# Will this change to a Trainium2 kernel pass its check?

The kernel runs 3 model parts in a row (starcoder3, gmlpb, pe) on the 8 cores of one Trainium2 chip. It is written with Tile and Bass and kept as a source tree under src/, which a build step joins into one file. The check builds it, runs it in the instruction-level simulator with the race detector on, and compares the outputs with a reference. The source before the change passes.

## The change

~~~diff
--- a/src/gmlp/enter.py
+++ b/src/gmlp/enter.py
@@ -44,7 +44,7 @@
             pe.wait(s.m["ghT"], s.m["win", b, side])
             for k in range(4):
                 for h in (0, 1):
-                    last = pe.e.matmul(ps[64 * h : 64 * h + 64, :256], lhsT=s.ghT[:, k], rhs=s.win[b][:, k, c + 256 * h : c + 256 * h + 256], start=False, stop=k == 3)
+                    last = pe.e.matmul(ps[64 * h : 64 * h + 64, :256], lhsT=s.ghT[:, k], rhs=s.win[b][:, c // 256 + h, k], start=False, stop=k == 3)
             act.wait(pe.mark(last), *s.m.get("uv_free", []))
             for h in (0, 1):
                 g = act.mark(act.e.activation(s.uv[to, 512 * j + 256 * h : 512 * j + 256 * h + 256], ps[64 * h : 64 * h + 64, :256], ACT.Gelu_apprx_tanh))
--- a/src/gmlp/gate.py
+++ b/src/gmlp/gate.py
@@ -58,7 +58,7 @@
     for k in range(12):
         pe.wait(thirds[k // 4])
         for h in (0, 1):
-            last = pe.e.matmul(ps[64 * h : 64 * h + 64, :256], lhsT=s.gpT[:, k], rhs=s.wout[b][:, k, 256 * h : 256 * h + 256], start=False, stop=k == 11)
+            last = pe.e.matmul(ps[64 * h : 64 * h + 64, :256], lhsT=s.gpT[:, k], rhs=s.wout[b][:, h, k], start=False, stop=k == 11)
     done = pe.mark(last)
     dve.wait(done)
     act.wait(done)
--- a/src/gmlp/order.py
+++ b/src/gmlp/order.py
@@ -7,39 +7,37 @@
     x, ready = s.y0[:64, :512], list(s.m["y0", 0])
     for b in (0, 1):
         enter.norm_in(s, b, x, ready)
-        if b == 0:
-            down.send(s, 0, 4, 1)
         fill(s, 11)
         enter.turn(s, b, ring)
         enter.seed(s, b, big)
         fill(s, 2)
         enter.project(s, b, big)
         if b == 0:
-            plan.load_win1(s, 1, (0, 1), [s.m["sv"], (s.pe, s.pe.n)])
-            down.own(s, 0, range(4, 5), s.down_ring, s.act)
+            plan.load_win(s, 1, 1, (0, 1), [s.m["sv"], (s.pe, s.pe.n)])
         else:
             down.settle(s)
-            down.send(s, 1, after=s.m["sv"])
-        fill(s, 8)
+            down.send(s, 0, 4, 1, after=s.m["sv"])
+            eplan.load(s, ("w_k", "w_q"), [s.m["sv"], s.m["wu_over"]])
+        fill(s, 7)
         pos.turn(s, b, ring)
-        fill(s, 8)
+        fill(s, 2)
         gate.mix(s, b, big)
         if b == 0:
-            plan.load_win1(s, 1, (2, 3), [s.m["gate"]])
-            plan.load_win1(s, 0, range(4), ())
+            plan.load_win(s, 1, 1, (2, 3), [s.m["gate"]])
+            plan.load_win(s, 1, 0, range(4), ())
             plan.load_rest1(s)
-            down.send_rows(s, 0, [s.m["gate"]])
+            eplan.load_bias(s)
         else:
-            down.send(s, 2, after=s.m["gate"])
+            down.own(s, 0, range(4, 5), s.down_ring, s.act)
         gate.seed(s, b, big, x, ready)
-        fill(s, 15)
+        fill(s, 12 - 2 * b)
         out = (s.gX, s.y1)[b]
         ready = gate.leave(s, b, s.banks.ring(1, 2, 3), out)
         x = out
-    eplan.load(s, ("w_up",), [s.m["gate"]])
+    eplan.load(s, ("w_v", "w_o"), [s.m["gate"]])
     gate.send(s, ready)
     down.settle(s)
-    eplan.load(s, ("w_down",), [s.m["all1", 0]])
+    eplan.load(s, ("w_up", "w_down"), [s.m["all1", 0]])
     eplan.load_scale(s, s.els, "ls_a", None)
     eplan.load_scale(s, s.elm, "ls_m", None)
     s.m["block1_over"] = [(s.pe, s.pe.n), (s.dve, s.dve.n), (s.act, s.act.n)]
--- a/src/gmlp/plan.py
+++ b/src/gmlp/plan.py
@@ -2,10 +2,13 @@
 from src.common.plan import region
 from src.gmlp.config import N
 def place(s):
-    s.win = [region(s, "F").take(f"win{b}", [128, 4, 3072]) for b in (0, 1)]
-    s.wout = [region(s, "C", 6144).take("wout0", [128, 12, 512]), region(s, "E", 15360).take("wout1", [128, 12, 512])]
+    s.win = [region(s, "F").take(f"win{b}", [128, 12, 4, 256]) for b in (0, 1)]
+    s.wout = [x.take(f"wout{b}", [128, 2, 12, 256]) for b, x in enumerate((region(s, "C", 6144), region(s, "E", 15360)))]
     d = region(s, "D")
     s.wpos_raw = d.take("wpos_raw", [128, 4, 512])
+    s.gs = [d.take(f"gs{b}", [128, 192]) for b in (0, 1)]
+    s.bs = [d.take(f"bs{b}", [128, 192]) for b in (0, 1)]
+    s.rows_a = d.take("rows_a", [128, 1024])
     old = region(s, "G", s.xown_byte)
     s.posT = [old.take(f"posT{b}", [128, 4, 512]) for b in (0, 1)]
     s.gX = d.take("gX", [64, 512])
@@ -13,34 +16,34 @@
     s.uv = d.take("uv", [128, 1536])
     s.sv, s.mixed = d.take("sv", [128, 4, 192]), d.take("mixed", [128, 4, 192])
     s.gate, s.gpT = d.take("gate", [64, 8, 192]), d.take("gpT", [128, 12, 64])
-    s.gs = [d.take(f"gs{b}", [128, 192]) for b in (0, 1)]
-    s.bs = [d.take(f"bs{b}", [128, 192]) for b in (0, 1)]
-    s.rows_a, s.rows_c = d.take("rows_a", [128, 1024]), region(s, "D", 28672).take("rows_c", [128, 1024])
-    s.y1 = region(s, "D", 27648).take("y1", [64, 512])
     s.gsm = d.take("gsm", [128, 48], F32)
+    d.at_ = max(d.at_, d.first + 20 * 1024)
+    s.rows_c, s.y1 = d.take("rows_c", [128, 1024]), d.take("y1", [64, 512])
+    assert d.at_ <= d.first + 24 * 1024
     s.bin_rows, s.bout_rows = [s.rows_a, s.rows_c], [s.rows_a[96:97, :512], s.rows_a[96:97, 512:]]
 def load_first(s, after):
     st, ins = s.stream, s.ins
-    s.m["win", 0, 0] = s.m["win", 0, 1] = st.slices(s.win[0], rows(ins[N + "w_in0"]), 1, after)
-    s.m["wout", 0] = st.slices(s.wout[0], rows(ins[N + "w_out0"]), 6)
+    s.sp.wait(*after)
+    for side in (1, 0):
+        load_win(s, 0, side, range(4), ())
+    for b in (0, 1):
+        s.m["wout", b] = [st.load(s.wout[b][:, h], rows(ins[N + f"w_out{b}"])[:, :, 256 * h : 256 * h + 256]) for h in (0, 1)]
 def _rows(s, out, b):
     return [s.stream.load(out[32 * i : 32 * i + 1, :], b[i * 1024 : (i + 1) * 1024].unsqueeze(0)) for i in range(3)]
-def load_second(s, up_over, quiet):
+def load_second(s, after):
     st, ins = s.stream, s.ins
-    s.sp.wait(*up_over)
+    s.sp.wait(*after)
     s.m["bin", 0] = _rows(s, s.rows_a, ins[N + "b_in0"])
-    s.sp.wait(*quiet)
     s.m["wpos", 0] = st.load(s.wpos_raw, rows(ins[N + "w_pos0"]))
     s.m["bout"] = [st.load(s.bout_rows[b], ins[N + f"b_out{b}"].unsqueeze(0)) for b in (0, 1)]
     s.m["gsbs"] = []
     for b in (0, 1):
         s.m["gsbs"] += [st.load(s.gs[b], ins[N + f"g_s{b}"].partition_broadcast(128)), st.load(s.bs[b], ins[N + f"b_s{b}"].partition_broadcast(128))]
-    s.m["wout", 1] = st.slices(s.wout[1], rows(ins[N + "w_out1"]), 6)
-def load_win1(s, side, ks, after):
+def load_win(s, b, side, ks, after):
     s.sp.wait(*after)
-    w, c = rows(s.ins[N + "w_in1"]), slice(1536 * side, 1536 * side + 1536)
+    w = rows(s.ins[N + f"w_in{b}"]).rearrange("p k (c f) -> p k c f", f=256)
     for k in ks:
-        s.m.setdefault(("win", 1, side), []).append(s.stream.load(s.win[1][:, k : k + 1, c], w[:, k : k + 1, c]))
+        s.m.setdefault(("win", b, side), []).append(s.stream.load(s.win[b][:, 6 * side : 6 * side + 6, k], w[:, k, 6 * side : 6 * side + 6]))
 def load_rest1(s):
     s.m["bin", 1] = _rows(s, s.rows_c, s.ins[N + "b_in1"])
     s.m["wpos", 1] = s.stream.load(s.wpos_raw, rows(s.ins[N + "w_pos1"]), s.m["pos_turned", 0])
--- a/src/gmlp/pos.py
+++ b/src/gmlp/pos.py
@@ -10,7 +10,7 @@
             last = pe.e.transpose(half(ps)[:, r * 128 : (r + 1) * 128], s.wpos_raw[:, p, r * 128 : (r + 1) * 128], s.c["ident"])
         done = pe.mark(last)
         reads.append(done)
-        clock.wait(done, s.m["residual_sent"], s.m["h_read"], s.m["folded", 0])
+        clock.wait(done, s.m["residual_sent"], s.m["h_read"], s.m["folded", 0, 0] if b else None)
         out, src = s.posT[b][:, :, p * 128 : (p + 1) * 128], half(ps)[:, :512].rearrange("p (r q) -> p r q", r=4)
         mark = clock.mark(clock.e.copy(out, src) if clock is s.act else clock.e.tensor_copy(out, src))
         ring.give(i, mark)
--- a/src/pe/mlp.py
+++ b/src/pe/mlp.py
@@ -7,7 +7,7 @@
         b, ps = ring.take(pe)
         pe.wait(s.m["e", "w_up"], s.m["eh2"])
         for k in range(8):
-            last = pe.e.matmul(ps[:, :T], lhsT=s.ew["w_up"][:, k, m * 128 : (m + 1) * 128], rhs=s.eh2[:, k], start=k == 0, stop=k == 7)
+            last = pe.e.matmul(ps[:, :T], lhsT=s.ew["w_up"][:, m, k], rhs=s.eh2[:, k], start=k == 0, stop=k == 7)
         blocks.append((b, ps[:, :T], pe.mark(last)))
     rstd, shift = s.espread[:, 0], s.espread[:, 1]
     dve.wait(*s.m["spread"], s.m["egw"])
@@ -29,7 +29,7 @@
             b, ps = ring.take(pe)
             pe.wait(s.m["e", "w_down"], s.m["ehid"])
             for k in range(4):
-                last = pe.e.matmul(ps, lhsT=s.ehid[:, k, t * 128 : (t + 1) * 128], rhs=s.ew["w_down"][:, k, j * 512 : (j + 1) * 512], start=k == 0, stop=k == 3)
+                last = pe.e.matmul(ps, lhsT=s.ehid[:, k, t * 128 : (t + 1) * 128], rhs=s.ew["w_down"][:, 2 * j : 2 * j + 2, k], start=k == 0, stop=k == 3)
             done = pe.mark(last)
             clock = s.dve if t % 2 else s.act
             clock.wait(done, *s.m["block1_over"])
--- a/src/pe/order.py
+++ b/src/pe/order.py
@@ -5,26 +5,26 @@
 from src.star.order import fill
 def run(s):
     B = s.banks.ring
-    own = lambda j, ring=s.down_ring, clock=s.act: down.own(s, j, range(5), ring, clock)
+    own = lambda j, ring: down.own(s, j, range(5), ring, s.act)
     consts.build_late(s)
     s.preload(ACT.Exp)
     qkv.tables(s, B(1, 2))
     fill(s, 31)
-    own(1)
     enter.own_columns(s, s.pid["pool"])
     plan.store_y1(s)
-    down.send(s, 3, after=s.m["all1", 0])
+    down.settle(s)
+    down.send(s, 1, after=s.m["all1", 0])
+    down.send_rows(s, 0)
+    down.send(s, 2)
     enter.normalise(s, [B(i) for i in (1, 2, 3, 4)])
-    down.send(s, 4)
     fill(s, 5)
     big, small = B(1, 2), B(3, 4)
-    sr, tr, mr = B(0, 7), B(3, 4), B(1)
+    sr, tr, mr = B(0, 2), B(3, 4), B(1)
     k, q = qkv.block(s, "w_k", big), qkv.block(s, "w_q", big)
     qkv.evacuate(s, "w_k", k, big, small)
     v = qkv.block(s, "w_v", big)
     qkv.evacuate(s, "w_q", q, big, small)
     qkv.evacuate(s, "w_v", v, big, small)
-    s.down_ring = B(5, 6, 2)
     for u in range(9):
         if u < 6:
             attend.scores(s, u, sr)
@@ -34,31 +34,40 @@
             attend.finish(s, u - 1)
         if u == 1:
             qkv.turn_v(s, small)
+        if u == 6:
+            down.settle(s)
+            down.send(s, 3)
         if u in (5, 8):
             attend.product(s, (u - 5) // 3, mr)
         if 2 <= u < 8:
             attend.turn(s, u - 2, tr)
     attend.send(s)
     s.preload(ACT.Gelu_apprx_tanh)
-    fill(s, 99)
-    down.settle(s)
-    own_ring, out_ring = B(0, 5), B(1, 2)
+    own_ring, out_ring = B(0, 1), B(2, 3)
+    own(1, own_ring)
     own(2, own_ring)
-    down.send_rows(s, 1, [s.m["emixall"]])
-    down.send(s, 5)
-    own(3, own_ring)
+    fill(s, 4)
     out.weight_sums(s, B(4))
     for t in range(3):
         out.tile(s, t, out_ring)
     out.send_stats(s)
-    out.send_x2(s, B(3))
-    own(4, own_ring)
-    out.statistics(s, [B(6), B(7)])
-    down.send_rows(s, 2, [s.m["eh2"]])
+    out.send_x2(s, B(4))
+    fill(s, 19)
+    out.statistics(s, [B(3), B(4)])
+    fill(s, 6)
+    down.settle(s)
+    down.send_rows(s, 1, [s.m["eh2"]])
+    down.send(s, 4)
+    own(3, own_ring)
+    fill(s, 99)
+    down.settle(s)
+    down.send(s, 5)
     mlp.up(s, B(1, 2, 3, 4))
     out.send_residual(s)
+    own(4, own_ring)
+    down.send_rows(s, 2)
+    mlp.down(s, B(4, 5, 6, 7))
     own(5, own_ring)
     down.send_rows(s, 3)
-    mlp.down(s, B(4, 5, 6, 7))
     mlp.own(s, B(1, 2))
 
--- a/src/pe/out.py
+++ b/src/pe/out.py
@@ -10,7 +10,7 @@
     pe.e.matmul(o, lhsT=s.c["ones"][0:1, :], rhs=s.ebo, start=True, stop=False)
     pe.wait(s.m["emixall"])
     for k in range(8):
-        last = pe.e.matmul(o, lhsT=s.emixall[:, k, t * 128 : (t + 1) * 128], rhs=s.ew["w_o"][:, k], start=False, stop=k == 7)
+        last = pe.e.matmul(o, lhsT=s.emixall[:, k, t * 128 : (t + 1) * 128], rhs=s.ew["w_o"][:, 0, k], start=False, stop=k == 7)
     done = pe.mark(last)
     slot, d = s.ehn.take(dve)
     dve.wait(done, s.m["els_a"], s.m["exown"])
@@ -45,7 +45,7 @@
     pe.wait(ready, s.m["e", "w_up"])
     for m in range(4):
         for k in range(8):
-            last = pe.e.matmul(ps[:, 2 * m : 2 * m + 2], lhsT=s.ew["w_up"][:, k, m * 128 : (m + 1) * 128], rhs=s.egb[:, k], start=k == 0, stop=k == 7)
+            last = pe.e.matmul(ps[:, 2 * m : 2 * m + 2], lhsT=s.ew["w_up"][:, m, k], rhs=s.egb[:, k], start=k == 0, stop=k == 7)
     done = pe.mark(last)
     dve.wait(done)
     dve.wait(dve.mark(dve.e.tensor_copy(s.egw, ps[:, :8].rearrange("p (m v) -> p m v", m=4))))
--- a/src/pe/plan.py
+++ b/src/pe/plan.py
@@ -5,7 +5,7 @@
 from src.pe.config import N, T, D, TILES
 def place(s):
     f, a, c, d = region(s, "F"), region(s, "A"), region(s, "C", 6144), region(s, "D")
-    s.ew = {n: a.take("e" + n, [128, k, m]) for n, k, m in (("w_k", 8, 128), ("w_q", 8, 128), ("w_v", 8, 128), ("w_o", 8, 128), ("w_up", 8, 512), ("w_down", 4, D))}
+    s.ew = {n: a.take("e" + n, sh) for n, sh in (("w_k", [128, 1, 8, 128]), ("w_q", [128, 1, 8, 128]), ("w_v", [128, 1, 8, 128]), ("w_o", [128, 1, 8, 128]), ("w_up", [128, 4, 8, 128]), ("w_down", [128, 4, 4, 256]))}
     s.all1 = c.take("all1", [128, 4, 512])
     s.emixall = c.take("emixall", [128, 8, T])
     s.els = c.take("els", [128, 128])
@@ -31,7 +31,7 @@
     s.elm = region(s, "E", 28672).take("elm", [48, D])
     s.ebo = region(s, "F", 24 * 1024 + 1536).take("ebo", [1, 128])
     s.all2 = [s.nc.dram_tensor(f"all2_{h}", [T, 512], s.y2.dtype) for h in range(2)]
-    s.out1 = s.nc.dram_tensor("out1", [512, 512], s.y2.dtype)
+    s.out1 = s.nc.dram_tensor("out1", [2, 512, 256], s.y2.dtype)
     g = region(s, "G", 2304, 4864)
     s.ecos, s.esin = g.take("ecos", [128, T]), g.take("esin", [128, T])
     s.eraw = [g.take(f"eraw{i}", [128, TILES, 32]) for i in range(2)]
@@ -47,13 +47,18 @@
     st, ins = s.stream, s.ins
     s.m["etab"] = [st.load(r, ins[N + n].rearrange("(p t) w -> p t w", p=128), after) for n, r in zip(("cos", "sin"), s.eraw)]
     s.m["ebo"] = st.load(s.ebo, ins[N + "b_o"].unsqueeze(0))
-    s.m["ebd"] = st.load(s.rows_c[96:97, :], ins[N + "b_down"].unsqueeze(0))
+def load_bias(s):
+    s.m["ebd"] = s.stream.load(s.rows_c[96:97, :], s.ins[N + "b_down"].unsqueeze(0))
 def load(s, names, after):
     s.sp.wait(*after)
     for n in names:
-        s.m["e", n] = s.stream.slices(s.ew[n], rows(s.ins[N + n]), 8)
+        w, src = s.ew[n], rows(s.ins[N + n])
+        f = w.shape[3]
+        s.m["e", n] = [s.stream.load(w[:, c], src[:, :, f * c : f * c + f]) for c in range(w.shape[1])]
 def load_scale(s, out, name, after):
     s.m["e" + name] = s.stream.load(out, s.ins[N + name].partition_broadcast(out.shape[0]), [after])
 def store_y1(s):
-    s.m["out1"] = s.stream.load(s.out1[:, :].rearrange("(i p) f -> p i f", p=128), s.all1, [s.m["all1", 0], s.m["all1", 3]])
+    ready = [s.m["all1", 0], s.m["all1", 3]]
+    for c in range(2):
+        s.m["out1"] = s.stream.load(s.out1[c].rearrange("(i p) f -> p i f", p=128), s.all1[:, :, 256 * c : 256 * c + 256], ready)
 
--- a/src/pe/qkv.py
+++ b/src/pe/qkv.py
@@ -11,7 +11,7 @@
     pe.wait(s.m["e", name])
     for k in (0, 4, 2, 6, 1, 5, 3, 7):
         pe.wait(s.m["ehT"][k])
-        last = pe.e.matmul(ps[:, :T], lhsT=s.ew[name][:, k], rhs=s.ehT[:, k], start=k == 0, stop=k == 7)
+        last = pe.e.matmul(ps[:, :T], lhsT=s.ew[name][:, 0, k], rhs=s.ehT[:, k], start=k == 0, stop=k == 7)
     return i, ps, pe.mark(last)
 def evacuate(s, name, acc, ring, rot_ring):
     i, ps, ready = acc
--- a/src/schedule.py
+++ b/src/schedule.py
@@ -50,9 +50,8 @@
 def finish(s, done):
     s.pool.wait(*s.exchange.last)
     s.pool.mark(s.pool.e.nop())
-    shown = {"out1": s.out1[:, :]}
-    for name, tensors in (("all0", s.all0), ("all2", s.all2)):
-        shown |= {(name, i): t[:, :] for i, t in enumerate(tensors)}
+    shown = {"out1": s.out1[:, :, :]}
+    shown |= {("all0", i): t[:, :, :] for i, t in enumerate(s.all0)} | {("all2", i): t[:, :] for i, t in enumerate(s.all2)}
     for key, t in shown.items():
         count, n = s.m[key]
         done[count.sem, n] = [t]
@@ -61,10 +60,12 @@
         done[e.sem, e.n] = []
     done[s.act.sem, s.act.n] = rest + [b[:] for b in s.arena.banks]
 def store(nc, s, outs):
+    by_columns = lambda t: t.rearrange("c t f -> t c f")
     for r, (f, n) in enumerate(down.ROWS):
-        nc.sync.dma_start(out=outs[0][:, f * 512 : (f + n) * 512], in_=s.all0[r][:, :])
+        out = outs[0][:, f * 512 : (f + n) * 512]
+        nc.sync.dma_start(out=out.rearrange("t (c f) -> t c f", f=256), in_=by_columns(s.all0[r][:, :, :]))
         if r == 0:
-            nc.sync.dma_start(out=outs[1], in_=s.out1[:, :])
+            nc.sync.dma_start(out=outs[1].rearrange("t (c f) -> t c f", f=256), in_=by_columns(s.out1[:, :, :]))
     for h in range(2):
         nc.sync.dma_start(out=outs[2][:, 512 * h : 512 * h + 512], in_=s.all2[h][:, :])
 
--- a/src/star/config.py
+++ b/src/star/config.py
@@ -4,5 +4,5 @@
 SCALE = 0.088388348
 A, B = (0, 384), (384, 256)
 PASSES = (A, B)
-CHUNKS = ((0, 2), (2, 3))
+CHUNKS = ((0, 2), (2, 2), (4, 1))
 
--- a/src/star/down.py
+++ b/src/star/down.py
@@ -6,18 +6,21 @@
 ROWS = ((0, 1), (1, 2), (3, 2), (5, 1))
 def place(s):
     b = region(s, "B")
-    s.wd = [b.take(f"wd{j}", [128, 6, 512]) for j in range(6)]
+    s.wd = [b.take(f"wd{j}", [128, 2, 6, 256]) for j in range(6)]
     s.bd80 = region(s, "E").take("bd80", [80, D])
     s.part = [region(s, "E", 5120 * (j % SLOTS)).take(f"part{j}", [128, TILES, 512]) for j in range(6)]
-    s.got = [region(s, "G", s.xown_byte).take("got0", [128, TILES, 512])]
+    s.got = [region(s, "G", s.xown_byte + 4096).take("got0", [128, TILES, 512])]
     s.got += [region(s, "B", 6144 * (j - 1)).take(f"got{j}", [128, TILES, 512]) for j in range(1, 5)]
     s.got += [region(s, "D", 14336).take("got5", [128, TILES, 512])]
     s.y0 = region(s, "C").take("y0", [80, D])
-    s.all0 = [s.nc.dram_tensor(f"all0_{r}", [640, 512 * n], s.y0.dtype) for r, (_, n) in enumerate(ROWS)]
-def load(s, after):
+    s.all0 = [s.nc.dram_tensor(f"all0_{r}", [2 * n, 640, 256], s.y0.dtype) for r, (_, n) in enumerate(ROWS)]
+def load(s, blocks, after):
+    s.sp.wait(*after)
+    for j in blocks:
+        c = 512 * j
+        s.m["wd", j] = [s.stream.load(s.wd[j][:, h], rows(s.ins[N + "w_down"])[:, :, c + 256 * h : c + 256 * h + 256]) for h in range(2)]
+def load_bias(s, after):
     s.m["bd80"] = s.stream.load(s.bd80, s.ins[N + "b_down"].partition_broadcast(80), after)
-    w = rows(s.ins[N + "w_down"])
-    s.m["wd"] = [s.stream.load(s.wd[j], w[:, :, 512 * j : 512 * j + 512]) for j in range(6)]
 def send_residual(s):
     s.m["x2s"] = s.exchange.scatter("x2", s.x2s, s.x2, "R (S p) i f -> S (i p) R f", [s.m["x2", t] for t in range(TILES)])
     s.m["residual_sent"] = s.exchange.read
@@ -29,11 +32,11 @@
     pe = s.pe
     c = next(i for i, (f, n) in enumerate(CHUNKS) if f <= t < f + n)
     b, ps = ring.take(pe)
-    pe.wait(s.m["hid", c], s.m["wd"][j])
+    pe.wait(s.m["hid", c], s.m["wd", j])
     for k in range(6):
         if k:
             yield
-        last = pe.e.matmul(ps, lhsT=s.hid[:, k, t * 128 : (t + 1) * 128], rhs=s.wd[j][:, k], start=k == 0, stop=k == 5)
+        last = pe.e.matmul(ps, lhsT=s.hid[:, k, t * 128 : (t + 1) * 128], rhs=s.wd[j][:, :, k], start=k == 0, stop=k == 5)
     done = pe.mark(last)
     def empty():
         over = (s.m["mixall_read"], s.m.get("x2b"), s.m["part_sent", j - SLOTS] if j >= SLOTS else None)
@@ -64,11 +67,11 @@
     out, src = s.y0[first:rows, js], ps[first:]
     done = clock.mark(clock.e.copy(out, src) if clock is s.act else clock.e.tensor_copy(out, src))
     ring.give(b, done)
-    s.m["folded", j] = mark
+    s.m["folded", j, tiles[0]] = mark
     s.m["y0", j] = [*s.m.get(("y0", j), []), done]
 def send_rows(s, r, after=()):
     f, w = ROWS[r]
-    out = s.all0[r][:, :].rearrange("(i s p) f -> s i p f", s=8, p=16)
+    out = s.all0[r][:, :, :].rearrange("c (i s p) f -> s i p c f", s=8, p=16)
     ready = [*(m for j in range(f, f + w) for m in s.m["y0", j]), *after]
     s.m["all0", r] = s.exchange.to_root(f"y0_{r}", lambda rank: [(out[rank], s.y0[:, f * 512 : (f + w) * 512])], ready)
 
--- a/src/star/order.py
+++ b/src/star/order.py
@@ -107,6 +107,8 @@
     wo = B(0, 1)
     for _ in range(5):
         next(s.attention)
+    kv_over = [*(s.m["acc", 1, j] for j in range(3)), s.m["vT", 1], s.m["kv_read", 1], s.m["rows_gone"]]
+    s.sp.wait(*kv_over)
     for t in range(5):
         for third, _ in enumerate(out.tile(s, t, wo)):
             next(s.attention, None)
@@ -115,45 +117,50 @@
         norm2.send_stats(s, t)
         if t:
             norm2.normalise(s, t - 1)
+        if t < 4:
+            down.load(s, [t], [s.m["mixall", t]])
     s.preload(ACT.Gelu_apprx_tanh)
     s.m["mixall_read"] = [(s.pe, s.pe.n)]
     attention_over = [(s.pe, s.pe.n), (s.dve, s.dve.n), (s.act, s.act.n), (s.pool, s.pool.n), *s.m["mix_read"]]
+    down.load_bias(s, s.m["mixall_read"])
+    down.load(s, [4], ())
     ring = B(2, 3, 4)
-    up.block(s, 0, 0, ring)
-    norm2.turn(s, 2, s.flip_ring)
-    norm2.normalise(s, 4)
-    up.block(s, 0, 1, ring)
-    norm2.turn(s, 3, s.flip_ring)
-    up.block(s, 0, 2, ring)
-    norm2.turn(s, 4, s.flip_ring)
-    down.send_residual(s)
-    for m in range(3, 6):
-        up.block(s, 0, m, ring)
-    down.load(s, [s.m["h2", 4], *s.m["mixall_read"], *(s.m["acc", 1, j] for j in range(3)), s.m["vT", 1], s.m["kv_read", 1]])
-    gplan.load_first(s, attention_over)
-    down.add_bias(s)
     s.down_ring = B(5, 6, 7, 0)
     for m in range(6):
-        up.block(s, 1, m, ring)
-        if m == 4:
-            for t in range(2):
-                _partial(s, t)
+        _whole(s, up.block(s, 0, m, ring))
+        if m < 3:
+            norm2.turn(s, 2 + m, s.flip_ring)
+        if m == 0:
+            norm2.normalise(s, 4)
+        if m == 2:
+            down.send_residual(s)
+    up0_over = [(s.pe, s.pe.n)]
+    down.load(s, [5], [s.m["h2", 4]])
+    gplan.load_first(s, attention_over)
+    gplan.load_second(s, up0_over)
+    eplan.load_early(s, [(s.act, s.act.n)])
+    down.add_bias(s)
+    for m in range(6):
+        _whole(s, up.block(s, 1, m, ring))
+        if m == 1:
+            for t in (0, 1):
+                _whole(s, down.partial(s, 0, t, s.down_ring, (s.dve, s.act)[t]))
             down.send(s, 0, 0, 2)
-    up_over = [(s.pe, s.pe.n), (s.act, s.act.n)]
     for t in (2, 3):
-        _partial(s, t)
+        _whole(s, down.partial(s, 0, t, s.down_ring, (s.dve, s.act)[t - 2]))
     down.send(s, 0, 2, 2)
-    gplan.load_second(s, up_over, s.m["got", 0])
-    eplan.load_early(s, up_over)
-    eplan.load(s, ("w_k", "w_q", "w_v", "w_o"), ())
     s.bulk = _bulk(s)
-    fill(s, 11)
+    fill(s, 13)
     down.own(s, 0, range(4), s.down_ring, s.act)
-def _partial(s, t):
-    for _ in down.partial(s, 0, t, s.down_ring, (s.dve, s.act)[t % 2]):
+def _whole(s, steps):
+    for _ in steps:
         pass
     down.settle(s)
 def _bulk(s):
+    for m in range(6):
+        down.settle(s)
+        yield from up.block(s, 2, m, s.down_ring)
+    s.m["wu_over"] = (s.pe, s.pe.n)
     for j, t in [(0, 4)] + [(j, t) for j in range(1, 6) for t in range(5)]:
         down.settle(s)
         yield from down.partial(s, j, t, s.down_ring, s.act)
--- a/src/star/up.py
+++ b/src/star/up.py
@@ -15,10 +15,15 @@
     b, ps = ring.take(pe)
     pe.wait(*(s.m["h2", t] for t in range(f, f + n)))
     for k in range(24):
+        if k and k % 4 == 0:
+            yield
         pe.wait(s.m["wu"][k])
         last = pe.e.matmul(ps[:, :w], lhsT=s.wu[:, k, m * 128 : (m + 1) * 128], rhs=s.h2[:, f : f + n, k // 3, k % 3], start=k == 0, stop=k == 23)
     done = pe.mark(last)
-    act.wait(done)
-    s.m["hid", c] = act.mark(act.e.activation(s.hid[:, m, t0 : t0 + w], ps[:, :w], ACT.Gelu_apprx_tanh, bias=col(s, N + "b_up", m), scale=1.0))
-    ring.give(b, s.m["hid", c])
+    def empty():
+        act.wait(done)
+        s.m["hid", c] = act.mark(act.e.activation(s.hid[:, m, t0 : t0 + w], ps[:, :w], ACT.Gelu_apprx_tanh, bias=col(s, N + "b_up", m), scale=1.0))
+        ring.give(b, s.m["hid", c])
+    s.unsettled = empty
+    yield
 
~~~

## Review

The diff moves or reshapes tiles in regions A to G (src/gmlp/plan.py, src/pe/plan.py, src/star/down.py) through the helper named region. Which places in src/ call region or take a tile, and at which offsets does each region call start?

~~~text
$ grep -rnE 'region\(|\.take\(f?"|\.take\("e"|def region|REGION|xown_byte' src
src/pe/plan.py:7:    f, a, c, d = region(s, "F"), region(s, "A"), region(s, "C", 6144), region(s, "D")
src/pe/plan.py:8:    s.ew = {n: a.take("e" + n, [128, k, m]) for n, k, m in (("w_k", 8, 128), ("w_q", 8, 128), ("w_v", 8, 128), ("w_o", 8, 128), ("w_up", 8, 512), ("w_down", 4, D))}
src/pe/plan.py:9:    s.all1 = c.take("all1", [128, 4, 512])
src/pe/plan.py:10:    s.emixall = c.take("emixall", [128, 8, T])
src/pe/plan.py:11:    s.els = c.take("els", [128, 128])
src/pe/plan.py:12:    under = lambda x, name, shape, dtype=F32: region(s, "F", x).take(name, shape, dtype)
src/pe/plan.py:14:    s.etmp = Ring([region(s, "A", at + 3072 * i).take(f"etmp{i}", [128, 2, T], F32) for i in range(2)])
src/pe/plan.py:15:    s.ehT, s.eh2 = a.take("ehT", [128, 8, T]), a.take("eh2", [128, 8, T])
src/pe/plan.py:18:    s.ev = f.take("ev", [128, TILES, 128])
src/pe/plan.py:20:    s.exn = Ring([f.take(f"exn{i}", [128, 512]) for i in range(3)])
src/pe/plan.py:21:    s.epT = Ring([f.take(f"epT{i}", [128, TILES, T]) for i in range(2)])
src/pe/plan.py:24:    s.ehown, s.emix = f.take("ehown", [128, T]), f.take("emix", [128, T])
src/pe/plan.py:25:    s.ex2, s.exown = f.take("ex2", [128, TILES, 128]), f.take("exown", [128, TILES, 128])
src/pe/plan.py:26:    s.ehid, s.ex2s = f.take("ehid", [128, 4, T]), f.take("ex2s", [48, 8, 128])
src/pe/plan.py:27:    s.ehn = Ring([f.take(f"ehn{i}", [128, 128]) for i in range(2)])
src/pe/plan.py:29:    s.ejunk = region(s, "F", 24 * 1024 + 1792).take("ejunk", [128, 128])
src/pe/plan.py:30:    s.epart, s.egot, s.y2 = d.take("epart", [128, TILES, D]), d.take("egot", [128, TILES, D]), d.take("y2", [48, D])
src/pe/plan.py:31:    s.elm = region(s, "E", 28672).take("elm", [48, D])
src/pe/plan.py:32:    s.ebo = region(s, "F", 24 * 1024 + 1536).take("ebo", [1, 128])
src/pe/plan.py:35:    g = region(s, "G", 2304, 4864)
src/pe/plan.py:36:    s.ecos, s.esin = g.take("ecos", [128, T]), g.take("esin", [128, T])
src/pe/plan.py:37:    s.eraw = [g.take(f"eraw{i}", [128, TILES, 32]) for i in range(2)]
src/pe/plan.py:38:    q = region(s, "G", s.xown_byte, s.xown_byte + 4096)
src/pe/plan.py:39:    r = region(s, "G", s.xown_byte + 8192, s.q_byte)
src/pe/plan.py:40:    s.ewide[0] = r.take("ewide0", [128, TILES, 128])
src/pe/plan.py:41:    s.e_rope = [Ring([x.take(f"erope_{n}{i}", [128, T]) for i in range(2)]) for n, x in zip("sab", (q, q, r))]
src/pe/plan.py:42:    s.est, s.egot_st, s.etot = q.take("est", [128, TILES, 2], F32), q.take("egot_st", [128, 8, TILES, 2], F32), q.take("etot", [128, TILES, 2], F32)
src/pe/plan.py:43:    s.egb, s.egw, s.evals = q.take("egb", [128, 8, 2]), q.take("egw", [128, 4, 2], F32), q.take("evals", [128, TILES, 2], F32)
src/pe/plan.py:44:    s.ehilo = q.take("ehilo", [128, TILES, 2, 2])
src/pe/plan.py:45:    s.esmall, s.eln = q.take("esmall", [128, 3, TILES], F32), q.take("eln", [128, TILES, 8], F32)
src/schedule.py:29:    g = s.g = region(s, "G")
src/schedule.py:32:    s.cos, s.sin = g.take("cos", [128, 640]), g.take("sin", [128, 640])
src/schedule.py:33:    small = g.take("small", [128, 8], F32)
src/schedule.py:35:    s.comb = g.take("comb", [128, 144])
src/schedule.py:36:    s.ga, s.ba = g.take("ga", [128, 24]), g.take("ba", [128, 24])
src/schedule.py:37:    early = s.early = region(s, "B", 28 * 1024)
src/schedule.py:38:    s.wide = [early.take(f"wide{i}", [128, 5, 128]) for i in range(2)]
src/common/plan.py:12:def region(s, span, first=0, last=None):
src/common/vectors.py:10:    s.vec_rows = region.take("vec_rows", [128, 128])
src/common/vectors.py:11:    s.vec_cols = region.take("vec_cols", [128, 128], F32)
(105 lines in all)
~~~

The listing gave part of 105 lines; region is defined at src/common/plan.py line 12, and src/gmlp/plan.py and src/star/down.py were cut off. How large are the spans A to G, and does region check overlap?

~~~text
$ cat -n src/common/plan.py | sed -n '1,70p'
1	from src.common.arena import Region
2	from src.common.kit import KB
3	SPANS = {
4	    "G": (0, 30),
5	    "A": (30, 66),
6	    "B": (66, 102),
7	    "C": (102, 120),
8	    "D": (120, 150),
9	    "E": (150, 180),
10	    "F": (180, 206),
11	}
12	def region(s, span, first=0, last=None):
13	    a, b = SPANS[span]
14	    return Region(s.arena, a * KB + first, a * KB + last if last else b * KB)
~~~

src/common/plan.py lines 3 to 14 give spans G 0 to 30, A 30 to 66, B 66 to 102, C 102 to 120, D 120 to 150, E 150 to 180, F 180 to 206, in units of KB, and region applies no overlap check in those lines. The diff rekeys folded, moves got0 and reshapes wd in src/star/down.py: who waits before a part slot or got tile is overwritten?

~~~text
$ cat -n src/star/down.py | sed -n '1,80p'
1	from src.common.fold import fold
2	from src.common.kit import ALU, rows
3	from src.common.plan import region
4	from src.star.config import N, CHUNKS, TILES, D
5	SLOTS = 3
6	ROWS = ((0, 1), (1, 2), (3, 2), (5, 1))
7	def place(s):
8	    b = region(s, "B")
9	    s.wd = [b.take(f"wd{j}", [128, 6, 512]) for j in range(6)]
10	    s.bd80 = region(s, "E").take("bd80", [80, D])
11	    s.part = [region(s, "E", 5120 * (j % SLOTS)).take(f"part{j}", [128, TILES, 512]) for j in range(6)]
12	    s.got = [region(s, "G", s.xown_byte).take("got0", [128, TILES, 512])]
13	    s.got += [region(s, "B", 6144 * (j - 1)).take(f"got{j}", [128, TILES, 512]) for j in range(1, 5)]
14	    s.got += [region(s, "D", 14336).take("got5", [128, TILES, 512])]
15	    s.y0 = region(s, "C").take("y0", [80, D])
16	    s.all0 = [s.nc.dram_tensor(f"all0_{r}", [640, 512 * n], s.y0.dtype) for r, (_, n) in enumerate(ROWS)]
17	def load(s, after):
18	    s.m["bd80"] = s.stream.load(s.bd80, s.ins[N + "b_down"].partition_broadcast(80), after)
19	    w = rows(s.ins[N + "w_down"])
20	    s.m["wd"] = [s.stream.load(s.wd[j], w[:, :, 512 * j : 512 * j + 512]) for j in range(6)]
21	def send_residual(s):
22	    s.m["x2s"] = s.exchange.scatter("x2", s.x2s, s.x2, "R (S p) i f -> S (i p) R f", [s.m["x2", t] for t in range(TILES)])
23	    s.m["residual_sent"] = s.exchange.read
24	def add_bias(s):
25	    x = s.x2s.rearrange("p R f -> p (R f)")
26	    s.dve.wait(s.m["x2s"], s.m["bd80"])
27	    s.m["x2b"] = s.dve.mark(s.dve.e.tensor_tensor(x, x, s.bd80, ALU.add))
28	def partial(s, j, t, ring, clock):
29	    pe = s.pe
30	    c = next(i for i, (f, n) in enumerate(CHUNKS) if f <= t < f + n)
31	    b, ps = ring.take(pe)
32	    pe.wait(s.m["hid", c], s.m["wd"][j])
33	    for k in range(6):
34	        if k:
35	            yield
36	        last = pe.e.matmul(ps, lhsT=s.hid[:, k, t * 128 : (t + 1) * 128], rhs=s.wd[j][:, k], start=k == 0, stop=k == 5)
37	    done = pe.mark(last)
38	    def empty():
39	        over = (s.m["mixall_read"], s.m.get("x2b"), s.m["part_sent", j - SLOTS] if j >= SLOTS else None)
40	        clock.wait(done, *over)
41	        out = s.part[j][:, t]
42	        mark = clock.mark(clock.e.copy(out, ps) if clock is s.act else clock.e.tensor_copy(out, ps))
43	        ring.give(b, mark)
44	        s.m["partial", j, t] = mark
45	    s.unsettled = empty
46	    yield
47	def settle(s):
48	    empty, s.unsettled = s.unsettled, None
49	    if empty:
50	        empty()
51	def send(s, j, t0=0, n=TILES, after=None):
52	    marks = [s.m["partial", j, t] for t in range(t0, t0 + n)]
53	    if (j, t0) == (0, 0):
54	        marks.append(s.exchange.signal("free", [s.m["residual_sent"], *s.m["h_read"]]))
55	    tiles = slice(t0, t0 + n)
56	    mark = s.exchange.scatter(f"dn{j}_{t0}", s.got[j][:, tiles], s.part[j][:, tiles], "R (S p) i f -> S (R p) i f", [*marks, after])
57	    s.m.setdefault(("got", j), []).append(mark)
58	    s.m.setdefault(("part_sent", j), []).append(s.exchange.read)
59	def own(s, j, tiles, ring, clock):
60	    js, first, rows = slice(j * 512, (j + 1) * 512), 16 * tiles[0], 16 * (tiles[-1] + 1)
61	    res = s.x2s.rearrange("p R f -> p (R f)")[:rows, js]
62	    b, ps, mark = fold(s, s.got[j], tiles, rows, s.m["got", j], ring, res, s.m["x2b"])
63	    clock.wait(mark)
64	    out, src = s.y0[first:rows, js], ps[first:]
65	    done = clock.mark(clock.e.copy(out, src) if clock is s.act else clock.e.tensor_copy(out, src))
66	    ring.give(b, done)
67	    s.m["folded", j] = mark
68	    s.m["y0", j] = [*s.m.get(("y0", j), []), done]
69	def send_rows(s, r, after=()):
70	    f, w = ROWS[r]
71	    out = s.all0[r][:, :].rearrange("(i s p) f -> s i p f", s=8, p=16)
72	    ready = [*(m for j in range(f, f + w) for m in s.m["y0", j]), *after]
73	    s.m["all0", r] = s.exchange.to_root(f"y0_{r}", lambda rank: [(out[rank], s.y0[:, f * 512 : (f + w) * 512])], ready)
~~~

In src/star/down.py line 13 places got1 to got4 at multiples of 6144 bytes in B, over the wd tiles of line 9, and lines 51 to 58 show that a send with after None hands the exchange its own partial marks, and for (0, 0) the free signal too. Which star tiles (h2, wu, hid, mixall) lie in A to G?

~~~text
$ grep -rnE 'region\(|take\(|_byte|SPANS|Ring\(\[' src/star
src/star/down.py:8:    b = region(s, "B")
src/star/down.py:9:    s.wd = [b.take(f"wd{j}", [128, 6, 512]) for j in range(6)]
src/star/down.py:10:    s.bd80 = region(s, "E").take("bd80", [80, D])
src/star/down.py:11:    s.part = [region(s, "E", 5120 * (j % SLOTS)).take(f"part{j}", [128, TILES, 512]) for j in range(6)]
src/star/down.py:12:    s.got = [region(s, "G", s.xown_byte).take("got0", [128, TILES, 512])]
src/star/down.py:13:    s.got += [region(s, "B", 6144 * (j - 1)).take(f"got{j}", [128, TILES, 512]) for j in range(1, 5)]
src/star/down.py:14:    s.got += [region(s, "D", 14336).take("got5", [128, TILES, 512])]
src/star/down.py:15:    s.y0 = region(s, "C").take("y0", [80, D])
src/star/down.py:31:    b, ps = ring.take(pe)
src/star/first.py:7:    f, b, d = region(s, "F"), region(s, "B"), region(s, "D")
src/star/first.py:8:    s.x = Ring([f.take(f"xin{i}", [128, D]) for i in range(4)])
src/star/first.py:9:    s.wq = b.take("wq", [128, 24, 384])
src/star/first.py:10:    s.wk, s.wv = s.early.take("wk", [128, 24, 32]), s.early.take("wv", [128, 24, 32])
src/star/first.py:11:    s.hT = (d.take("hTa", [128, 24, 384]), d.take("hTb", [128, 24, 256]))
src/star/first.py:12:    s.ln_junk = region(s, "D", 18432).take("ln_junk", [128, D])
src/star/first.py:13:    s.gab = s.early.take("gab", [128, 2, 24], F32)
src/star/first.py:14:    s.ln_small = s.early.take("ln_small", [128, TILES, 44], F32)
src/star/first.py:71:        b, ps = ring.take(s.pe)
src/star/norm2.py:9:    t = region(s, "G", 2304, 2304 + 2560)
src/star/norm2.py:10:    s.norm_st = t.take("norm_st", [128, TILES, 2], F32)
src/star/norm2.py:11:    s.norm_got = [t.take(f"norm_got{i}", [128, 8, 2], F32) for i in range(TILES)]
src/star/norm2.py:12:    s.norm_c = [t.take(f"norm_c{i}", [128, 7], F32) for i in range(TILES)]
src/star/norm2.py:13:    s.hn = Ring([t.take(f"hn{i}", [128, 384]) for i in range(2)])
src/star/norm2.py:14:    s.hown = [s.g.take(f"hown{i}", [128, 3, 128]) for i in range(TILES)]
src/star/norm2.py:15:    s.h2 = region(s, "D").take("h2", [128, TILES, 8, 3, 128])
src/star/norm2.py:21:    slot, hn = s.hn.take(dve)
src/star/norm2.py:27:    b, ps = ring.take(pe)
src/star/order.py:39:    accs = [B(j).take(s.pe) for j in range(4)]
src/star/up.py:6:    s.wu = region(s, "A").take("wu", [128, 24, 768])
src/star/up.py:7:    q = region(s, "G", s.q_byte)
src/star/up.py:8:    s.hid = q.take("hid", [128, 6, T])
src/star/up.py:15:    b, ps = ring.take(pe)
src/star/attend.py:7:    f = region(s, "F")
src/star/attend.py:9:    s.pT = Ring([f.take(f"pT{i}", [128, 4, 3, 128]) for i in range(2)])
src/star/attend.py:10:    s.mix = [f.take(f"mix{t}", [128, 3, 128]) for t in range(TILES)]
src/star/attend.py:11:    e = region(s, "E")
src/star/attend.py:12:    s.mixall = [e.take(f"mixall{t}", [128, 8, 3, 128]) for t in range(TILES)]
src/star/attend.py:21:    b, ps = ring.take(pe)
src/star/attend.py:50:    b, ps = ring.take(pe)
src/star/qkv.py:11:    s.q, s.k, s.vT, s.v = (g.take(n, sh) for n, sh in (("q", [128, 3, T]), ("k", [128, T]), ("vT", [128, T]), ("v", [128, 5, 128])))
(60 lines in all)
~~~

The diff changes fills and sends in src/pe/order.py and a fill in src/star/order.py; their step counts bear on the cross-core overwrites of wd by got (src/star/down.py line 13). Where in src/ are fill, scatter, signal and gather called or defined?

~~~text
$ grep -rnE 'fill\(s|def (scatter|signal|to_root|gather|fill|fold)|exchange\.(scatter|signal|to_root|[a-z_]+)\(|h_read|residual_sent|mixall_read|rows_gone|wu_over' src
src/pe/mlp.py:40:        s.m["egot", j] = s.exchange.scatter(f"edn{j}", s.egot[:, :, j * 512 : (j + 1) * 512], s.epart[:, :, j * 512 : (j + 1) * 512], "R (S p) i f -> S (R p) i f", marks)
src/pe/mlp.py:52:        s.m["all2", j] = s.exchange.to_root(f"y2_{j}", lambda rank: [(out[rank], s.y2[:, js])], [mark])
src/pe/order.py:12:    fill(s, 31)
src/pe/order.py:19:    fill(s, 5)
src/pe/order.py:32:            fill(s, 3)
src/pe/order.py:43:    fill(s, 99)
src/pe/attend.py:36:    s.m["emixall"] = s.exchange.gather("emix", s.emixall, s.emix, "R p t -> S p R t", [s.m["emix", h] for h in (0, 1)])
src/pe/out.py:25:    s.m["est"] = s.exchange.gather("est", s.egot_st, s.est, "R p i t -> S p R i t", [s.m["ex2", t] for t in range(TILES)])
src/pe/out.py:27:    s.m["ex2s"] = s.exchange.scatter("ex2", s.ex2s, s.ex2, "R (S p) i f -> S (i p) R f", [s.m["ex2", t] for t in range(TILES)])
src/pe/out.py:39:    s.m["eh2"] = s.exchange.gather("eh", s.eh2, s.ehown, "R p t -> S p R t", [mark])
src/common/consts.py:3:def fill(s, t, value, *cuts):
src/common/consts.py:15:    s.m["ident"] = fill(s, t["ident"], 0.0, (eq, 1.0, 0, [[-1, 128]], 1))
src/common/consts.py:16:    s.m["ones"] = fill(s, t["ones"], 1.0)
src/common/consts.py:17:    s.m["rot_half"] = fill(s, t["rot_half"], 0.0, (eq, -1.0, -64, [[-1, 128]], 1), (eq, 1.0, 64, [[-1, 128]], 1))
src/common/consts.py:18:    s.m["diag"] = fill(s, t["diag"], 0.0, (ge, HIDDEN, 0, [[-1, 128]], 1))
src/common/consts.py:19:    s.m["edge"] = fill(s, t["edge"], 0.0, (gt, HIDDEN, 0, [[1, 128]], -1))
src/common/fold.py:13:def fold(s, got, tiles, rows, arrived, ring, residual, ready):
src/common/fold.py:23:def fold_halves(s, got, tiles, n, arrived, ring, bias):
src/common/exchange.py:22:    def signal(self, name, after=()):
src/common/exchange.py:29:    def gather(self, name, out, in_, pattern, after=(), **sizes):
src/common/exchange.py:31:    def scatter(self, name, out, in_, pattern, after=(), **sizes):
src/common/exchange.py:33:    def to_root(self, name, parts_of, after=()):
src/gmlp/pos.py:13:        clock.wait(done, s.m["residual_sent"], s.m["h_read"], s.m["folded", 0])
src/gmlp/order.py:12:        fill(s, 11)
src/gmlp/order.py:15:        fill(s, 2)
src/gmlp/order.py:23:        fill(s, 8)
src/gmlp/order.py:25:        fill(s, 8)
src/gmlp/order.py:35:        fill(s, 15)
src/gmlp/gate.py:30:    s.m["gate"] = s.exchange.scatter(f"gate{b}", s.gate, s.mixed, "R (S p) i f -> S (i p) R f", marks)
src/gmlp/gate.py:71:        s.m["all1", first] = s.exchange.gather(f"y1_{first}", out, in_, "R (i p) f -> S (R p) i f", ready, p=16)
src/gmlp/enter.py:65:    s.m["sv"] = s.exchange.scatter(f"sv{b}", s.sv, v, "R (i p) (S f) -> S (R p) i f", [done], p=16)
src/star/down.py:22:    s.m["x2s"] = s.exchange.scatter("x2", s.x2s, s.x2, "R (S p) i f -> S (i p) R f", [s.m["x2", t] for t in range(TILES)])
src/star/down.py:23:    s.m["residual_sent"] = s.exchange.read
src/star/down.py:39:        over = (s.m["mixall_read"], s.m.get("x2b"), s.m["part_sent", j - SLOTS] if j >= SLOTS else None)
src/star/down.py:54:        marks.append(s.exchange.signal("free", [s.m["residual_sent"], *s.m["h_read"]]))
src/star/down.py:56:    mark = s.exchange.scatter(f"dn{j}_{t0}", s.got[j][:, tiles], s.part[j][:, tiles], "R (S p) i f -> S (R p) i f", [*marks, after])
src/star/down.py:73:    s.m["all0", r] = s.exchange.to_root(f"y0_{r}", lambda rank: [(out[rank], s.y0[:, f * 512 : (f + w) * 512])], ready)
src/star/norm2.py:17:    s.m["stats", t] = s.exchange.gather(f"st{t}", s.norm_got[t], s.norm_st[:, t], "R p t -> S p R t", [s.m["x2", t]])
src/star/norm2.py:37:    s.m["h2", t] = s.exchange.gather(f"h{t}", s.h2[:, t], s.hown[t], "R p h t -> S p R h t", [mark])
src/star/norm2.py:38:    s.m["h_read"] = [*s.m.get("h_read", []), s.exchange.read]
(48 lines in all)
~~~

Those greps place h2 over D (src/star/norm2.py line 15), wu in A (src/star/up.py line 6) and mixall in E (src/star/attend.py line 12), but some lines were cut. Hazards: got1 to got4 landing on another core's live wd; got0 at its new bytes in G; h2 tile 4 and wu read late in the bulk; the earlier wd load over B. What does src/common/exchange.py make a scatter wait for on the receiving core?

~~~text
$ cat -n src/common/exchange.py | sed -n '1,75p'
1	from concourse.replica_groups import CoreAddress, get_dma_mask_from_physical, logical_to_physical_core_id
2	from src.common.clock import Count
3	LANES = 6
4	ROOT_TOTAL = 96
5	class Exchange:
6	    def __init__(self, tc, pool):
7	        self.tc, self.pool, self.n = tc, pool, 0
8	        self.lanes = [Count(tc, f"sent{i}") for i in range(LANES)]
9	        self.last = [None] * LANES
10	    def _lane(self):
11	        i = self.n % LANES
12	        self.n += 1
13	        self.pool.wait(self.last[i])
14	        return i, self.lanes[i]
15	    def _send(self, name, out, in_, after, sizes, **form):
16	        arrived = Count(self.tc, "x_" + name)
17	        i, lane = self._lane()
18	        self.pool.wait(*after)
19	        self.pool.e.remote_dma_broadcast_einops(out, in_, arrived.sem, lane.sem, sizes=sizes or None, **form)
20	        self.last[i] = self.read = lane.expect(self.pool.e.remote_dma_broadcast_local_sem_inc)
21	        return arrived.expect(16)
22	    def signal(self, name, after=()):
23	        arrived = Count(self.tc, "x_" + name)
24	        i, lane = self._lane()
25	        self.pool.wait(*after)
26	        ins = self.pool.e.remote_sem_update_broadcast(arrived.sem, lane.sem).ins
27	        self.last[i] = lane.expect(ins.local_sem_inc())
28	        return arrived.expect(ins.remote_sem_inc())
29	    def gather(self, name, out, in_, pattern, after=(), **sizes):
30	        return self._send(name, out, in_, after, sizes, repeat=pattern)
31	    def scatter(self, name, out, in_, pattern, after=(), **sizes):
32	        return self._send(name, out, in_, after, sizes, rearrange=pattern)
33	    def to_root(self, name, parts_of, after=()):
34	        n = len(parts_of(0))
35	        return self._direct(name, lambda rank: [(0, out, in_) for out, in_ in parts_of(rank)], 16 * n, ROOT_TOTAL * n, after, True)
36	    def to_group(self, name, parts_of, after=()):
37	        near = lambda rank: [(4 * (rank // 4) + r, out, in_) for out, in_ in parts_of(rank) for r in range(4)]
38	        n = 16 * len(near(0))
39	        return self._direct(name, near, n, n, after, False)
40	    def _direct(self, name, sends_of, most, total, after, to_root):
41	        arrived = Count(self.tc, "x_" + name)
42	        i, lane = self._lane()
43	        local, arrivals = {}, [0] * 8
44	        for arm in self.pool.e.switch_core_id():
45	            for count, n in after:
46	                self.pool.e.wait_ge(count.sem, n)
47	            rank, base = arm.logical % 8, arm.logical - arm.logical % 8
48	            engines = 0
49	            for to, out, in_ in sends_of(rank):
50	                phys = logical_to_physical_core_id(base + to, arm.node_id_4)
51	                peer, mask = CoreAddress.from_physical(phys), get_dma_mask_from_physical(arm.pa.phys, phys)
52	                self.pool.e.remote_dma(out, in_, arrived.sem, lane.sem, peer.pnc, peer.rid, mask)
53	                engines += mask.bit_count()
54	                if rank not in local:
55	                    arrivals[to] += mask.bit_count()
56	            local[rank] = engines
57	            if engines < most:
58	                self.pool.e.nop().then_inc(lane.sem, most - engines)
59	            if to_root and rank:
60	                self.pool.e.nop().then_inc(arrived.sem, total)
61	        assert all(a == total or not a for a in arrivals), arrivals
62	        self.last[i] = self.read = lane.expect(most)
63	        return arrived.expect(total)
~~~

The lines of src/pe/order.py printed by the grep show fill(s, 31), fill(s, 5), fill(s, 3) on line 32 and fill(s, 99), but not for which u line 32 runs. The diff puts send(3) at u equal to 6 with no after. Which fills stand ahead of it?

~~~text
$ cat -n src/pe/order.py | sed -n '1,64p'
1	from src.common import consts
2	from src.common.kit import ACT
3	from src.pe import attend, enter, mlp, out, plan, qkv
4	from src.star import down
5	from src.star.order import fill
6	def run(s):
7	    B = s.banks.ring
8	    own = lambda j, ring=s.down_ring, clock=s.act: down.own(s, j, range(5), ring, clock)
9	    consts.build_late(s)
10	    s.preload(ACT.Exp)
11	    qkv.tables(s, B(1, 2))
12	    fill(s, 31)
13	    own(1)
14	    enter.own_columns(s, s.pid["pool"])
15	    plan.store_y1(s)
16	    down.send(s, 3, after=s.m["all1", 0])
17	    enter.normalise(s, [B(i) for i in (1, 2, 3, 4)])
18	    down.send(s, 4)
19	    fill(s, 5)
20	    big, small = B(1, 2), B(3, 4)
21	    sr, tr, mr = B(0, 7), B(3, 4), B(1)
22	    k, q = qkv.block(s, "w_k", big), qkv.block(s, "w_q", big)
23	    qkv.evacuate(s, "w_k", k, big, small)
24	    v = qkv.block(s, "w_v", big)
25	    qkv.evacuate(s, "w_q", q, big, small)
26	    qkv.evacuate(s, "w_v", v, big, small)
27	    s.down_ring = B(5, 6, 2)
28	    for u in range(9):
29	        if u < 6:
30	            attend.scores(s, u, sr)
31	            attend.start(s, u, sr)
32	            fill(s, 3)
33	        if 1 <= u < 7:
34	            attend.finish(s, u - 1)
35	        if u == 1:
36	            qkv.turn_v(s, small)
37	        if u in (5, 8):
38	            attend.product(s, (u - 5) // 3, mr)
39	        if 2 <= u < 8:
40	            attend.turn(s, u - 2, tr)
41	    attend.send(s)
42	    s.preload(ACT.Gelu_apprx_tanh)
43	    fill(s, 99)
44	    down.settle(s)
45	    own_ring, out_ring = B(0, 5), B(1, 2)
46	    own(2, own_ring)
47	    down.send_rows(s, 1, [s.m["emixall"]])
48	    down.send(s, 5)
49	    own(3, own_ring)
50	    out.weight_sums(s, B(4))
51	    for t in range(3):
52	        out.tile(s, t, out_ring)
53	    out.send_stats(s)
54	    out.send_x2(s, B(3))
55	    own(4, own_ring)
56	    out.statistics(s, [B(6), B(7)])
57	    down.send_rows(s, 2, [s.m["eh2"]])
58	    mlp.up(s, B(1, 2, 3, 4))
59	    out.send_residual(s)
60	    own(5, own_ring)
61	    down.send_rows(s, 3)
62	    mlp.down(s, B(4, 5, 6, 7))
63	    mlp.own(s, B(1, 2))
~~~

src/common/exchange.py lines 15 to 21 make a scatter wait a local lane and its after list, with no receiver check, and src/pe/order.py lines 28 to 32 put three steps per u below 6. Which lines of src/ advance s.bulk, define fill or set down_ring?

~~~text
$ grep -rnE 's\.bulk|def fill|down_ring|next\(|_bulk|wait_all|barrier' src
src/pe/order.py:8:    own = lambda j, ring=s.down_ring, clock=s.act: down.own(s, j, range(5), ring, clock)
src/pe/order.py:27:    s.down_ring = B(5, 6, 2)
src/common/consts.py:3:def fill(s, t, value, *cuts):
src/gmlp/order.py:6:    ring, big, s.down_ring = s.banks.ring(1, 2), s.banks.ring(3, 4, 0), s.banks.ring(5, 6, 7)
src/gmlp/order.py:19:            down.own(s, 0, range(4, 5), s.down_ring, s.act)
src/star/down.py:30:    c = next(i for i, (f, n) in enumerate(CHUNKS) if f <= t < f + n)
src/star/order.py:68:    qkv.send_kv(s, 1, *next(qkv.block(s, 1, None, accs)), accs)
src/star/order.py:79:            next(units)
src/star/order.py:109:        next(s.attention)
src/star/order.py:112:            next(s.attention, None)
src/star/order.py:135:    s.down_ring = B(5, 6, 7, 0)
src/star/order.py:149:    s.bulk = _bulk(s)
src/star/order.py:151:    down.own(s, 0, range(4), s.down_ring, s.act)
src/star/order.py:153:    for _ in down.partial(s, 0, t, s.down_ring, (s.dve, s.act)[t % 2]):
src/star/order.py:156:def _bulk(s):
src/star/order.py:159:        yield from down.partial(s, j, t, s.down_ring, s.act)
src/star/order.py:160:def fill(s, n):
src/star/order.py:163:        next(s.bulk, None)
~~~

Of the fills of src/gmlp/order.py, which the earlier grep placed at lines 12, 15, 23, 25 and 35, the diff changes the last three. Which banks and down_ring does the head of that file set, and what remote sends and marks stand after the last fill of block 1, from which all1 is sent?

~~~text
$ cat -n src/gmlp/order.py | sed -n '1,43p'
1	from src.gmlp import enter, gate, plan, pos
2	from src.pe import plan as eplan
3	from src.star import down
4	from src.star.order import fill
5	def run(s):
6	    ring, big, s.down_ring = s.banks.ring(1, 2), s.banks.ring(3, 4, 0), s.banks.ring(5, 6, 7)
7	    x, ready = s.y0[:64, :512], list(s.m["y0", 0])
8	    for b in (0, 1):
9	        enter.norm_in(s, b, x, ready)
10	        if b == 0:
11	            down.send(s, 0, 4, 1)
12	        fill(s, 11)
13	        enter.turn(s, b, ring)
14	        enter.seed(s, b, big)
15	        fill(s, 2)
16	        enter.project(s, b, big)
17	        if b == 0:
18	            plan.load_win1(s, 1, (0, 1), [s.m["sv"], (s.pe, s.pe.n)])
19	            down.own(s, 0, range(4, 5), s.down_ring, s.act)
20	        else:
21	            down.settle(s)
22	            down.send(s, 1, after=s.m["sv"])
23	        fill(s, 8)
24	        pos.turn(s, b, ring)
25	        fill(s, 8)
26	        gate.mix(s, b, big)
27	        if b == 0:
28	            plan.load_win1(s, 1, (2, 3), [s.m["gate"]])
29	            plan.load_win1(s, 0, range(4), ())
30	            plan.load_rest1(s)
31	            down.send_rows(s, 0, [s.m["gate"]])
32	        else:
33	            down.send(s, 2, after=s.m["gate"])
34	        gate.seed(s, b, big, x, ready)
35	        fill(s, 15)
36	        out = (s.gX, s.y1)[b]
37	        ready = gate.leave(s, b, s.banks.ring(1, 2, 3), out)
38	        x = out
39	    eplan.load(s, ("w_up",), [s.m["gate"]])
40	    gate.send(s, ready)
41	    down.settle(s)
42	    eplan.load(s, ("w_down",), [s.m["all1", 0]])
43	    eplan.load_scale(s, s.els, "ls_a", None)
~~~

The earlier grep put the gate scatter at line 30 and the all1 gather at line 71 of src/gmlp/gate.py. A receiver of all1 knows of other cores what those sends wait for: after which PE work and marks does each core send its rows?

~~~text
$ cat -n src/gmlp/gate.py | sed -n '22,72p'
22	        for p in (2 * two, 2 * two + 1):
23	            o, bias = ps[:, 192 * (p % 2) : 192 * (p % 2) + 192], col(s, N + f"b_pos{b}", p)
24	            if clock is act:
25	                mark = act.mark(act.e.activation(s.mixed[:, p], o, ACT.Identity, bias=bias, scale=1.0))
26	            else:
27	                mark = dve.mark(dve.e.tensor_scalar(s.mixed[:, p], o, bias, None, ALU.add))
28	        ring.give(i, mark)
29	        marks.append(mark)
30	    s.m["gate"] = s.exchange.scatter(f"gate{b}", s.gate, s.mixed, "R (S p) i f -> S (i p) R f", marks)
31	    s.m["mixed_free"] = [s.exchange.read]
32	def seed(s, b, ring, x, ready):
33	    i, ps = s.m["out_bank"] = ring.take(s.pe)
34	    s.pe.wait(s.m["bout"], *ready)
35	    for lhsT, rhs in ((s.c["ones"][96:97, :P], s.bout_rows[b]), (s.c["ident"][:P, :P], x)):
36	        for h in (0, 1):
37	            s.pe.e.matmul(ps[64 * h : 64 * h + 64, :256], lhsT=lhsT, rhs=rhs[:, 256 * h : 256 * h + 256], start=rhs is not x, stop=False)
38	def leave(s, b, ring, out):
39	    dve, pe, act = s.dve, s.pe, s.act
40	    u, gate, thirds = s.uv[:P, :], s.gate.rearrange("p R f -> p (R f)"), []
41	    dve.wait(s.m["gate"], s.m["gelu"])
42	    for j in range(3):
43	        c = slice(512 * j, 512 * j + 512)
44	        mark = dve.mark(dve.e.tensor_tensor(u[:, c], u[:, c], gate[:, c], ALU.mult))
45	        i, ps = ring.take(pe)
46	        pe.wait(mark)
47	        for k in range(4):
48	            last = pe.e.transpose(half(ps)[:, k * 64 : (k + 1) * 64], u[:, (4 * j + k) * 128 : (4 * j + k + 1) * 128], s.c["ident"][:P, :P])
49	        done = pe.mark(last)
50	        clock = (act, act, dve)[j]
51	        clock.wait(done)
52	        dst, src = s.gpT[:, 4 * j : 4 * j + 4], half(ps)[:, :256].rearrange("p (k t) -> p k t", k=4)
53	        thirds.append(clock.mark(clock.e.copy(dst, src) if clock is act else clock.e.tensor_copy(dst, src)))
54	        ring.give(i, thirds[-1])
55	    s.m["uv_free"] = [done, s.m["v_sent"]]
56	    i, ps = s.m["out_bank"]
57	    pe.wait(s.m["wout", b])
58	    for k in range(12):
59	        pe.wait(thirds[k // 4])
60	        for h in (0, 1):
61	            last = pe.e.matmul(ps[64 * h : 64 * h + 64, :256], lhsT=s.gpT[:, k], rhs=s.wout[b][:, k, 256 * h : 256 * h + 256], start=False, stop=k == 11)
62	    done = pe.mark(last)
63	    dve.wait(done)
64	    act.wait(done)
65	    marks = [dve.mark(dve.e.tensor_copy(out[:, :256], ps[:P, :256])), act.mark(act.e.copy(out[:, 256:], ps[P:, :256]))]
66	    ring.give(i, *marks)
67	    return marks
68	def send(s, ready):
69	    for first, n in ((0, 3), (3, 1)):
70	        out, in_ = s.all1[:, first : first + n], s.y1[16 * first : 16 * (first + n)]
71	        s.m["all1", first] = s.exchange.gather(f"y1_{first}", out, in_, "R (i p) f -> S (R p) i f", ready, p=16)
~~~

The grep put fill at src/star/order.py lines 160 to 163, and src/gmlp/order.py line 6 sets down_ring to banks 5, 6 and 7, apart from sr in the diff. Steps of the bulk decide whether all1 proves that every core has left wd2 before got3 arrives. How many bulk steps does fill(s, n) take, and what precedes the wd loads?

~~~text
$ cat -n src/star/order.py | sed -n '104,163p'
104	        yield
105	def back(s):
106	    B = s.banks.ring
107	    wo = B(0, 1)
108	    for _ in range(5):
109	        next(s.attention)
110	    for t in range(5):
111	        for third, _ in enumerate(out.tile(s, t, wo)):
112	            next(s.attention, None)
113	            if t in (2, 3) and third == 0:
114	                norm2.turn(s, t - 2, s.flip_ring)
115	        norm2.send_stats(s, t)
116	        if t:
117	            norm2.normalise(s, t - 1)
118	    s.preload(ACT.Gelu_apprx_tanh)
119	    s.m["mixall_read"] = [(s.pe, s.pe.n)]
120	    attention_over = [(s.pe, s.pe.n), (s.dve, s.dve.n), (s.act, s.act.n), (s.pool, s.pool.n), *s.m["mix_read"]]
121	    ring = B(2, 3, 4)
122	    up.block(s, 0, 0, ring)
123	    norm2.turn(s, 2, s.flip_ring)
124	    norm2.normalise(s, 4)
125	    up.block(s, 0, 1, ring)
126	    norm2.turn(s, 3, s.flip_ring)
127	    up.block(s, 0, 2, ring)
128	    norm2.turn(s, 4, s.flip_ring)
129	    down.send_residual(s)
130	    for m in range(3, 6):
131	        up.block(s, 0, m, ring)
132	    down.load(s, [s.m["h2", 4], *s.m["mixall_read"], *(s.m["acc", 1, j] for j in range(3)), s.m["vT", 1], s.m["kv_read", 1]])
133	    gplan.load_first(s, attention_over)
134	    down.add_bias(s)
135	    s.down_ring = B(5, 6, 7, 0)
136	    for m in range(6):
137	        up.block(s, 1, m, ring)
138	        if m == 4:
139	            for t in range(2):
140	                _partial(s, t)
141	            down.send(s, 0, 0, 2)
142	    up_over = [(s.pe, s.pe.n), (s.act, s.act.n)]
143	    for t in (2, 3):
144	        _partial(s, t)
145	    down.send(s, 0, 2, 2)
146	    gplan.load_second(s, up_over, s.m["got", 0])
147	    eplan.load_early(s, up_over)
148	    eplan.load(s, ("w_k", "w_q", "w_v", "w_o"), ())
149	    s.bulk = _bulk(s)
150	    fill(s, 11)
151	    down.own(s, 0, range(4), s.down_ring, s.act)
152	def _partial(s, t):
153	    for _ in down.partial(s, 0, t, s.down_ring, (s.dve, s.act)[t % 2]):
154	        pass
155	    down.settle(s)
156	def _bulk(s):
157	    for j, t in [(0, 4)] + [(j, t) for j in range(1, 6) for t in range(5)]:
158	        down.settle(s)
159	        yield from down.partial(s, j, t, s.down_ring, s.act)
160	def fill(s, n):
161	    down.settle(s)
162	    for _ in range(n):
163	        next(s.bulk, None)
~~~

The got0 move (src/star/down.py line 12 in the diff) reaches from xown_byte plus 4096 to plus 9216, where src/pe/plan.py lines 39 to 41 place ewide0 and erope_b. Which G tiles are set around xown_byte and q_byte, and which lines name ewide and e_rope?

~~~text
$ grep -rnE 'xown_byte =|q_byte =|s\.x2 =|s\.x2s =|s\.xown =|s\.x2s, |s\.xown, |ewide|e_rope|g\.at_|"x2s?"|"xown"|"(wo|bo)"' src
src/pe/plan.py:23:    s.ewide = [None, under(f.at_ - f.first, "ewide1", [128, TILES, 128], BF)]
src/pe/plan.py:40:    s.ewide[0] = r.take("ewide0", [128, TILES, 128])
src/pe/plan.py:41:    s.e_rope = [Ring([x.take(f"erope_{n}{i}", [128, T]) for i in range(2)]) for n, x in zip("sab", (q, q, r))]
src/pe/qkv.py:7:    s.m["etables"] = rope.tables(s, s.eraw, s.m["etab"], TILES, 32, False, s.ewide, ring, (s.ecos, s.esin))
src/pe/qkv.py:25:    slot, q = s.e_rope[0].take(dve)
src/pe/qkv.py:29:    done = rope.apply(s, s.c["rot_pair"], s.m["rot_pair"], q, mark, s.ecos, s.esin, s.m["etables"], out, rot_ring, s.e_rope[1:])
src/pe/qkv.py:30:    s.e_rope[0].give(slot, done)
src/schedule.py:43:    s.q_byte = g.at_ - g.first
src/star/down.py:22:    s.m["x2s"] = s.exchange.scatter("x2", s.x2s, s.x2, "R (S p) i f -> S (i p) R f", [s.m["x2", t] for t in range(TILES)])
src/star/down.py:26:    s.dve.wait(s.m["x2s"], s.m["bd80"])
src/star/norm2.py:17:    s.m["stats", t] = s.exchange.gather(f"st{t}", s.norm_got[t], s.norm_st[:, t], "R p t -> S p R t", [s.m["x2", t]])
src/star/qkv.py:12:    at = g.at_ - g.first
src/star/qkv.py:15:    s.x2s = region(s, "G", at).take("x2s", [80, 8, 384])
src/star/out.py:7:    s.wo = c.take("wo", [128, 24, 384])
src/star/out.py:8:    s.xown_byte = g.at_ - g.first
src/star/out.py:9:    s.xown = g.take("xown", [128, TILES, 384])
src/star/out.py:10:    s.x2 = g.take("x2", [128, TILES, 384])
src/star/out.py:12:    s.bo = tail.take("bo", [1, 384])
src/star/out.py:17:    s.m["xown"] = st.load(s.xown, x[:, :, bass.ds(pid * 384, 384)])
src/star/out.py:18:    s.m["bo"] = st.load(s.bo, s.ins[N + "b_o"].unsqueeze(0))
src/star/out.py:19:    s.m["wo"] = st.slices(s.wo, rows(s.ins[N + "w_o"]), 12)
src/star/out.py:23:    pe.wait(s.m["bo"], s.m["ones"])
src/star/out.py:27:        pe.wait(s.m["wo"][k])
src/star/out.py:33:    dve.wait(done, s.m["xown"])
src/star/out.py:36:    act.wait(x2, s.m.get(("x2", t - 1)))
src/star/out.py:37:    s.m["x2", t] = act.mark(act.e.activation(s.junk, s.x2[:, t], ACT.Square, accum_out=st[:, 1:2]))
~~~

The lines showed fill taking n bulk steps after one settle, and src/star/out.py lines 9 and 10 placing xown at xown_byte and x2 behind it. They did not show rope.tables' writers in ewide0, nor what else lies in B, so those stay open. The bulk count leaves wd2 without a cross-core guard when send(3) runs. Does the check report that remote write of got3 against wd2 as a race?

## Verdict

1. The change puts 36 chunk 2 steps (six blocks of six) before the partials, six steps each: (0,4) is steps 37 to 42, j=1 43 to 72, j=2 73 to 102, j=3 103 to 132.
2. src/star/down.py lines 9 and 13 put got3 at B+12288, where wd2 starts too. Scatter writes it on other cores, and src/common/exchange.py lines 15 to 21 wait for the local lane and the given marks. A receiver must therefore have finished partial(2).
3. Before, all1 followed 11+2*(11+2+8+8+15)=99 steps; partial(2) ended at step 66 and partial(3) at 96, so all1 guarded send(3) and send(4).
4. Now all1 follows 13+(11+2+7+2+12)+(11+2+7+2+10)=79 steps. It covers wd0 and wd1 (to step 72) for send(1) and send(2), but not wd2 (to 102), read in the later fill(31).
5. send(3) at u=6 has no after; local steps are 79+31+5+18=133. The emixall gather follows it; own(1), which would wait for remote got, moved behind it, and own(2) stands behind it as before. A faster core can write got3 while another core's PE still reads wd2.
6. send(4) follows eh2, behind emixall, so wd3 is covered. h2 tile 4 starts at D+24576, exactly at the asserted limit. down_ring is 5, 6, 7, apart from sr. posT1 covers got0 tiles 0 to 3 only, so folded[0,0] fits.
7. Open: ewide0 over got0 tile 4, and the early wd loads in B. The wd2 overwrite weighs most: a data race.

Forecast: data race.

## The check

~~~text
tile_stack_starcoder3_gmlpb_pe.py: 39 modules, 1837 lines
E   concourse.bass_interp.WorkerRaceCondition: Worker process crashed during simulation: 1 (exit code 1), 3 (exit code 1), 4 (exit code 1), 5 (exit code 1), 7 (exit code 1), 8 (exit code 1)
E   Worker 1 raised bass_rust.RaceCondition: Multi-core race on timed_kernel/got3_210: prior op issued by core 0, current op issued by core 6 (detected on core 0)
E   WRITE(timed_kernel/got3_210) without proper synchronization with prior op READ(timed_kernel/wd2_196) which is core 0 PE instruction #1394, but this WRITE is only synchronized with core 0 PE instructions through #1370.
E   Prior Instruction I-17524 :  PE Matmult wait:S[act]>=147 out=[dt.float32@bank7_set:[[512, 128], [1, 512]]] in=[dt.bfloat16@timed_kernel/wd2_196_set:[[3072, 128], [1536, 2], [1, 256]], dt.bfloat16@timed_kernel/hid_171_set+512:[[3840, 128], [1, 128]]] start_tensor_calc=True stop_tensor_calc=False tile_size=(128, 128) tile_position=(0, 0)  layer=timed_kernel
E   Current Instruction I-20571 :  PL RemoteDMABroadcastHostgenTriggerAnt wait:S[act]>=168 out=[dt.bfloat16@timed_kernel/got3_210_set:[[2560, 128], [1, 2560]]] in=[dt.bfloat16@timed_kernel/part3_204_set:[[2560, 128], [1, 2560]]] contiguous_bytes=5120 remote_sem=155 remote_sem_name=x_dn3_0 local_sem_update=SyncUpdate(sync_type='semaphore', id=117, ant_name='sent1', update_mode='sem-add-imm', update_value=16, update_reg=None) src_stride_d=4194304 src_stride_i=262144 src_stride_j=0 dst_stride_s=4194304 dst_stride_i=262144 dst_stride_j=0 dim_i=16 dim_j=1 dst_shared=False cce=0 cce_dtype=0 replica_group_size=8 port_peer_only=False  layer=timed_kernel
E   Prior READ AP: PhysicalAccessPattern(ap=[[3072, 128], [1536, 2], [1, 256]], offset=0, dtype=dt.bfloat16, dynamic_ap_info=None, memref='timed_kernel/wd2_196', memsetref='timed_kernel/wd2_196_set', shape_register=None, bass_ap=None)
E   Current WRITE AP: PhysicalAccessPattern(ap=[[2560, 16], [1, 2560]], offset=245760, dtype=dt.bfloat16, dynamic_ap_info=None, memref='timed_kernel/got3_210', memsetref='timed_kernel/got3_210_set', shape_register=None, bass_ap=None)
E   Shadow view of prior READ:1869
E   Shadow view of current WRITE:2136
E   Prior Instruction Traceback:
E     File "test_sim_stack_starcoder3_gmlpb_pe.py", line 1161, in test_tile_stack_starcoder3_gmlpb_pe
E       _rtest()
E     File "test_sim_stack_starcoder3_gmlpb_pe.py", line 867, in test_tile_stack_starcoder3_gmlpb_pe
E       _ret = tile_stack_starcoder3_gmlpb_pe_kernel(tc, ins, outs)
E     File "src/main.py:16, in tile_stack_starcoder3_gmlpb_pe_kernel
E       schedule__run(tc, {k: whole(v) for k, v in ins.items()}, [whole(o) for o in outs])
E     File "src/schedule.py:24, in schedule__run
E       pe_order__run(s)
E     File "src/pe/order.py:12, in pe_order__run
E       star_order__fill(s, 31)
E     File "src/star/order.py:170, in star_order__fill
E       next(s.bulk, None)
E     File "src/star/order.py:166, in star_order___bulk
E       yield from star_down__partial(s, j, t, s.down_ring, s.act)
E     File "src/star/down.py:39, in star_down__partial
E       last = pe.e.matmul(ps, lhsT=s.hid[:, k, t * 128 : (t + 1) * 128], rhs=s.wd[j][:, :, k], start=k == 0, stop=k == 5)
E   Current Instruction Traceback:
E     File "test_sim_stack_starcoder3_gmlpb_pe.py", line 1161, in test_tile_stack_starcoder3_gmlpb_pe
E       _rtest()
E     File "test_sim_stack_starcoder3_gmlpb_pe.py", line 867, in test_tile_stack_starcoder3_gmlpb_pe
E       _ret = tile_stack_starcoder3_gmlpb_pe_kernel(tc, ins, outs)
E     File "src/main.py:16, in tile_stack_starcoder3_gmlpb_pe_kernel
E       schedule__run(tc, {k: whole(v) for k, v in ins.items()}, [whole(o) for o in outs])
E     File "src/schedule.py:24, in schedule__run
E       pe_order__run(s)
E     File "src/pe/order.py:39, in pe_order__run
E       star_down__send(s, 3)
E     File "src/star/down.py:59, in star_down__send
E       mark = s.exchange.scatter(f"dn{j}_{t0}", s.got[j][:, tiles], s.part[j][:, tiles], "R (S p) i f -> S (R p) i f", [*marks, after])
E     File "src/common/exchange.py:32, in scatter
...
E       self.pool.e.remote_dma_broadcast_einops(out, in_, arrived.sem, lane.sem, sizes=sizes or None, **form)
E     File "concourse/bass.py", line 830, in remote_dma_broadcast_einops
E   (The other workers' errors are in this exception's `raised`, and on stderr.)
1 failed
~~~

## Finding the cause

The check answered with a race: core 6 writes got3 in send(3) at src/pe/order.py line 39 over wd2, which core 0's PE reads under fill(31) at line 12. Other hazards stayed open. Do the other workers in check.log name got3 too or another tile?

~~~text
$ grep -rnE 'RaceCondition|without proper synchronization|SemaphoreRace|uninitialized|potentially' check.log
31:bass_rust.RaceCondition: Multi-core race on timed_kernel/got3_210: prior op issued by core 6, current op issued by core 2 (detected on core 6)
99:bass_rust.RaceCondition: Multi-core race on timed_kernel/got3_210: prior op issued by core 2, current op issued by core 6 (detected on core 2)
167:bass_rust.RaceCondition: Multi-core race on timed_kernel/got3_210: prior op issued by core 7, current op issued by core 6 (detected on core 7)
235:bass_rust.RaceCondition: Multi-core race on timed_kernel/got3_210: prior op issued by core 3, current op issued by core 6 (detected on core 3)
303:bass_rust.RaceCondition: Multi-core race on timed_kernel/got3_210: prior op issued by core 0, current op issued by core 6 (detected on core 0)
371:bass_rust.RaceCondition: Multi-core race on timed_kernel/got3_210: prior op issued by core 4, current op issued by core 3 (detected on core 4)
437:E   concourse.bass_interp.WorkerRaceCondition: Worker process crashed during simulation: 1 (exit code 1), 3 (exit code 1), 4 (exit code 1), 5 (exit code 1), 7 (exit code 1), 8 (exit code 1)
438:E   Worker 1 raised bass_rust.RaceCondition: Multi-core race on timed_kernel/got3_210: prior op issued by core 0, current op issued by core 6 (detected on core 0)
439:E   WRITE(timed_kernel/got3_210) without proper synchronization with prior op READ(timed_kernel/wd2_196) which is core 0 PE instruction #1394, but this WRITE is only synchronized with core 0 PE instructions through #1370.
~~~

The race message of worker 1 names wd2 and got3 as the pair; the got2 arrival mark that src/star/down.py collects under the key got is a list, and a send hands its after to pool.wait beside single marks. Does the clock's wait in src/common accept nested lists and None?

~~~text
$ grep -rnE 'def wait|def flat|isinstance|def expect|def mark|wait_ge|yield from|for m in|for x in' src/common
src/common/clock.py:7:    def expect(self, by):
src/common/clock.py:14:    def wait(self, *marks):
src/common/clock.py:18:            if isinstance(mark, list):
src/common/clock.py:23:                self.e.wait_ge(count.sem, n)
src/common/clock.py:25:    def mark(self, ins):
src/common/exchange.py:46:                self.pool.e.wait_ge(count.sem, n)
~~~

Each printed check.log line that starts with bass_rust.RaceCondition names got3, and the one printed with its prior read names wd2, and src/common/clock.py line 18 tests a mark for list. The fix would hand the got2 list to the Pool's wait. Do lines 14 to 24 wait for each entry of a list, and skip None?

~~~text
$ cat -n src/common/clock.py | sed -n '1,32p'
1	class Count:
2	    def __init__(self, tc, name):
3	        self.name, self.sem, self.n = name, tc.alloc_semaphore(name), 0
4	    def add(self, ins, by=1):
5	        ins.then_inc(self.sem, by)
6	        return self.expect(by)
7	    def expect(self, by):
8	        self.n += by
9	        return (self, self.n)
10	class Clock(Count):
11	    def __init__(self, tc, engine, name):
12	        super().__init__(tc, name)
13	        self.e, self.seen = engine, {}
14	    def wait(self, *marks):
15	        for mark in marks:
16	            if mark is None:
17	                continue
18	            if isinstance(mark, list):
19	                self.wait(*mark)
20	                continue
21	            count, n = mark
22	            if self.seen.get(count.name, 0) < n:
23	                self.e.wait_ge(count.sem, n)
24	                self.seen[count.name] = n
25	    def mark(self, ins):
26	        return self.add(ins)
27	class Ring:
28	    def __init__(self, slots):
29	        self.slots, self.credit, self.n = slots, [[] for _ in slots], 0
30	    def take(self, clock):
31	        i, slot, marks = self.open()
32	        clock.wait(*marks)
~~~

The traceback places send(3) at src/pe/order.py line 39 and the fill that reads wd2 at line 12. The patch needs the exact line of send(3), and the Pool's later work must not be needed by the got2 arrival. Which sends stand ahead of and behind it in the changed file?

~~~text
$ cat -n src/pe/order.py | sed -n '8,73p'
8	    own = lambda j, ring: down.own(s, j, range(5), ring, s.act)
9	    consts.build_late(s)
10	    s.preload(ACT.Exp)
11	    qkv.tables(s, B(1, 2))
12	    fill(s, 31)
13	    enter.own_columns(s, s.pid["pool"])
14	    plan.store_y1(s)
15	    down.settle(s)
16	    down.send(s, 1, after=s.m["all1", 0])
17	    down.send_rows(s, 0)
18	    down.send(s, 2)
19	    enter.normalise(s, [B(i) for i in (1, 2, 3, 4)])
20	    fill(s, 5)
21	    big, small = B(1, 2), B(3, 4)
22	    sr, tr, mr = B(0, 2), B(3, 4), B(1)
23	    k, q = qkv.block(s, "w_k", big), qkv.block(s, "w_q", big)
24	    qkv.evacuate(s, "w_k", k, big, small)
25	    v = qkv.block(s, "w_v", big)
26	    qkv.evacuate(s, "w_q", q, big, small)
27	    qkv.evacuate(s, "w_v", v, big, small)
28	    for u in range(9):
29	        if u < 6:
30	            attend.scores(s, u, sr)
31	            attend.start(s, u, sr)
32	            fill(s, 3)
33	        if 1 <= u < 7:
34	            attend.finish(s, u - 1)
35	        if u == 1:
36	            qkv.turn_v(s, small)
37	        if u == 6:
38	            down.settle(s)
39	            down.send(s, 3)
40	        if u in (5, 8):
41	            attend.product(s, (u - 5) // 3, mr)
42	        if 2 <= u < 8:
43	            attend.turn(s, u - 2, tr)
44	    attend.send(s)
45	    s.preload(ACT.Gelu_apprx_tanh)
46	    own_ring, out_ring = B(0, 1), B(2, 3)
47	    own(1, own_ring)
48	    own(2, own_ring)
49	    fill(s, 4)
50	    out.weight_sums(s, B(4))
51	    for t in range(3):
52	        out.tile(s, t, out_ring)
53	    out.send_stats(s)
54	    out.send_x2(s, B(4))
55	    fill(s, 19)
56	    out.statistics(s, [B(3), B(4)])
57	    fill(s, 6)
58	    down.settle(s)
59	    down.send_rows(s, 1, [s.m["eh2"]])
60	    down.send(s, 4)
61	    own(3, own_ring)
62	    fill(s, 99)
63	    down.settle(s)
64	    down.send(s, 5)
65	    mlp.up(s, B(1, 2, 3, 4))
66	    out.send_residual(s)
67	    own(4, own_ring)
68	    down.send_rows(s, 2)
69	    mlp.down(s, B(4, 5, 6, 7))
70	    own(5, own_ring)
71	    down.send_rows(s, 3)
72	    mlp.own(s, B(1, 2))
~~~

Clock.wait takes nested lists and skips None (src/common/clock.py lines 14 to 24), and the printed file has send(2) at line 18, send(3) at line 39 and own(2) at line 48. The got2 arrival comes from every core after its partial(2) marks. Does making the Pool wait for it before send(3) order core 0's wd2 reads ahead of got3?

The race detector names got3 written by core 6 over wd2, which core 0's PE reads in fill(s, 31) at src/pe/order.py line 12. got3 and wd2 both start at B+12288. The change prepends 36 chunk 2 steps to the bulk, so partial(2) spans steps 73 to 102, while all1 proves only 79 steps on the other cores. The added down.send(s, 3) at line 39 carries no after, and own(1) and own(2), which would wait for got marks, come later at lines 47 and 48. Beyond what all1 proves, send(3) waits for its own core's partial(3) marks and a local lane. Each core's send(2) waits for its own partial(2) marks, so the arrival of got2 from all cores proves that the wd2 reads are over. The try makes send(3) wait for it.

~~~diff
--- a/src/pe/order.py
+++ b/src/pe/order.py
@@ -36,7 +36,7 @@
             qkv.turn_v(s, small)
         if u == 6:
             down.settle(s)
-            down.send(s, 3)
+            down.send(s, 3, after=s.m["got", 2])
         if u in (5, 8):
             attend.product(s, (u - 5) // 3, mr)
         if 2 <= u < 8:
~~~

The check likely passes: got3 is then ordered after every core's partial(2), and got4 stays behind eh2, which follows emixall and so all partial(3) reads. The wait likely causes no deadlock, since each core issues send(2) before it reaches send(3). A later got5 or mlp conflict remains the main doubt.

~~~text
tile_stack_starcoder3_gmlpb_pe.py: 39 modules, 1837 lines
Relative error of output 0 in the simulator: 5.228e-03
Relative error of output 1 in the simulator: 7.930e-03
Relative error of output 2 in the simulator: 8.590e-03
1 passed
~~~

## Why

In src/star/down.py, got3 and wd2 both begin at B+12288, so one core's send(3) writes over wd2 on the others. The change puts 36 chunk 2 steps first in the bulk, so partial(2) spans steps 73 to 102, while all1 follows only 79; send(3), moved in src/pe/order.py to u equal to 6, has no after. The check raised RaceCondition: core 6's got3 write against core 0's PE read of wd2 under fill(s, 31). Adding only after=s.m["got", 2] to send(3) passed; each core sends got2 after its own partial(2) marks.

In these runs, got3's write over wd2 held where the Pool first waited for an arrival that every core sent after its wd2 reads, and failed where the arrivals it had waited for could precede those reads.

Read before the verdict: src/common/plan.py:1-70, src/star/down.py:1-80, src/common/exchange.py:1-75, src/pe/order.py:1-64, src/gmlp/order.py:1-43, src/gmlp/gate.py:22-72, src/star/order.py:104-163.
